# Will this change to a Trainium2 kernel pass its check?

The kernel runs 3 model parts in a row (pythia1b, helium, granmoe) on the 8 cores of one Trainium2 chip. It is written with Tile and Bass and kept as a source tree under src/, which a build step joins into one file. The check builds it, runs it in the instruction-level simulator with the race detector on, and compares the outputs with a reference. The source before the change passes.

## The change

~~~diff
--- a/src/common/arena.py
+++ b/src/common/arena.py
@@ -3,7 +3,7 @@
 from concourse import mybir
 BF16, F32 = mybir.dt.bfloat16, mybir.dt.float32
 WIDTH = {BF16: 2, F32: 4}
-PHASES = ("front", "qk", "attend", "up", "down_b", "down_a", "gate_up", "singles", "hdown", "decode", "final")
+PHASES = ("front", "qk", "attend", "up", "down_b", "down_a", "gate_up", "hdown", "decode", "final")
 ZONES = {"const": (0, 6656), "w1": (6656, 61568), "w2": (68224, 32768), "w3": (100992, 40960), "act": (141952, 70400)}
 TOTAL = 212736
 BANKS = 8
--- a/src/granmoe/attend.py
+++ b/src/granmoe/attend.py
@@ -52,6 +52,7 @@
         k.release(bank, ready)
 def mix(k, bank):
     k.bank(bank)
+    k.hold(k.pe, *k.values_made)
     out, p = k.a.f32(bank, P, 48), k.a["g_p"]
     for pair in range(PAIRS):
         for lane in range(LANES):
--- a/src/granmoe/body.py
+++ b/src/granmoe/body.py
@@ -2,15 +2,15 @@
 from src.common.kit import take
 from src.common.shapes import OWN
 from src.common.warm import warm_wide
-from src.granmoe import attend, finish, project
+from src.granmoe import attend, finish, prepare, project
 from src.helium import body as h_body
 from src.helium import finish as h_finish
 from src.pythia1b import finish as p_finish
 from src.pythia1b import second
-FILL = 2
+FILL = 1
 def decode(k, lane_1):
     k.act.preload_act_table_set("natural_log_exp_and_others")
-    late, lane_0 = second.down_late(k, (0, 1, 2, 3)), h_finish.fold_on_dve(k, 0)
+    late, lane_0 = second.down_late(k, (1, 2, 3)), h_finish.fold_on_dve(k, 0)
     squared = project.inputs(k, 6)
     take(lane_1)
     h_body.send_lane(k, 1)
@@ -18,17 +18,21 @@
     projected = project.products(k, 5)
     take(late, FILL)
     project.keep(k, 5, projected)
+    prepare.sort_values(k)
+    take(lane_0, 1)
     scored = attend.scores(k, 4)
-    powers = attend.powers(k, 4, attend.top(k, 4, scored))
+    found = attend.top(k, 4, scored)
+    take(lane_0, 1)
+    powers = attend.powers(k, 4, found)
     take(late)
     k.late_parts = k.now("act")
     take(lane_0)
+    attend.sums(k, (6, 5), powers)
+    mixed = attend.mix(k, 1)
     folded = h_finish.fold(k, 1, 0)
-    attend.sums(k, (6, 5), powers)
+    k.part_z = attend.output(k, 4, mixed)
     halves = [(slice(96 * n, 96 * n + 96), k.a[f"rows_h{n}"][:, :OWN]) for n in range(2)]
     k.pieces_h = to_rows(k, k.a["own_h"], halves, 2, ("act", "dve"), folded, k.folded_h)
-    mixed = attend.mix(k, 1)
-    k.part_z = attend.output(k, 4, mixed)
     finish.residual(k, 6)
 def late_rows(k):
     p_finish.open_late(k, (5, 0))
--- a/src/granmoe/load.py
+++ b/src/granmoe/load.py
@@ -1,12 +1,8 @@
 from src.common.shapes import P
 from src.granmoe.config import LANES
-STAGES = (slice(0, 8), slice(8, 14), slice(14, 22), slice(22, 24))
-def _past(k, name):
-    return k.ins["granmoe_" + name][:, 0].rearrange("b (p l) e -> p b (l e)", l=LANES)
-def keys(k):
-    return [("k_past", k.a["k_past"], _past(k, "k_past"))]
-def values(k):
-    return [(f"v_stage{n}", k.a[f"v_stage{n}"], _past(k, "v_past")[:, seqs]) for n, seqs in enumerate(STAGES)]
+def past(k, name, to):
+    source = k.ins["granmoe_" + name][:, 0].rearrange("b (p l) e -> p b (l e)", l=LANES)
+    return [(to, k.a[to], source)]
 def projections(k):
     loads = []
     for name, to in (("w_q", "g_wq"), ("w_k", "g_wk"), ("w_v", "g_wv")):
--- a/src/granmoe/plan.py
+++ b/src/granmoe/plan.py
@@ -4,10 +4,7 @@
 SMALL = 8192
 BUFFERS = [
     ("k_past", "act", 36864, (ROWS, SEQS, LANES * HEAD), BF16, "front", "down_b"),
-    ("v_stage0", "w1", 56832, (ROWS, 8, LANES * HEAD), BF16, "singles", "hdown"),
-    ("v_stage1", "act", 9216, (ROWS, 6, LANES * HEAD), BF16, "singles", "hdown"),
-    ("v_stage2", "act", 45056, (ROWS, 8, LANES * HEAD), BF16, "singles", "hdown"),
-    ("v_stage3", "act", 67712, (ROWS, 2, LANES * HEAD), BF16, "singles", "hdown"),
+    ("v_stage", "act", 36864, (ROWS, SEQS, LANES * HEAD), BF16, "hdown", "decode"),
     ("v_past", "w1", 44544, (ROWS, LANES, SEQS * HEAD), BF16, "hdown", "decode"),
     ("g_wq", "act", 49152, (P, TILES, 2 * HEAD), BF16, "front", "up"),
     ("g_wk", "act", 51200, (P, TILES, HEAD), BF16, "front", "up"),
--- a/src/granmoe/prepare.py
+++ b/src/granmoe/prepare.py
@@ -3,7 +3,6 @@
 from src.common.kit import ALU
 from src.common.shapes import P
 from src.granmoe.config import COLUMNS, HEAD, LANES, NEW, PAST, ROWS, SEQS, TILES
-from src.granmoe.load import STAGES
 from src.pythia1b.plan import GAIN_G
 GROUP = 3
 def constants(k):
@@ -42,12 +41,12 @@
     k.hold(k.pool, k.gate_up_done)
     k.parts_cleared = k.settle("pool", k.pool.memset(k.a["recv_z"], 0.0))
 def sort_values(k):
-    k.hold(k.dve, k.gate_up_done)
-    for n, seqs in enumerate(STAGES):
-        k.hold(k.dve, k.loaded[f"v_stage{n}"])
-        source = k.a[f"v_stage{n}"].rearrange("p b (l e) -> p l b e", l=LANES)
-        by_lane = k.a["v_past"].rearrange("p l (b e) -> p l b e", b=SEQS)[:, :, seqs, :]
-        k.values_made = k.done("dve", k.dve.tensor_copy(by_lane, source))
+    source, k.values_made = k.a["v_stage"].rearrange("p b (l e) -> p l b e", l=LANES), ()
+    for lane, engine in enumerate(("dve", "dve", "act", "act")):
+        on, copy = (k.dve, k.dve.tensor_copy) if engine == "dve" else (k.act, k.act.copy)
+        k.hold(on, k.loaded["v_stage"])
+        by_lane = k.a["v_past"][:, lane].rearrange("p (b e) -> p b e", b=SEQS)
+        k.values_made += (k.done(engine, copy(by_lane, source[:, lane])),)
 def _turned(k, w, outs):
     by_cos, by_sin = (k.a["f_tmp"][:, n, :].rearrange("p (d h e) -> p d h e", d=TILES, h=2) for n in range(2))
     k.hold(k.dve, k.now("dve"))
--- a/src/helium/body.py
+++ b/src/helium/body.py
@@ -39,7 +39,6 @@
         down.keep_part(k, d, bank, down.product(k, d, bank, range(6, 7) if d < 3 else range(7)), "act")
     k.folded_early = finish.fold_early(k, 4, opened)
     prepare.cross_output(k)
-    prepare.sort_values(k)
 def down_lane(k, lane):
     for n, d in enumerate(range(8 + lane, 16, 2)):
         bank = DOWN_BANKS[n % 4]
--- a/src/helium/plan.py
+++ b/src/helium/plan.py
@@ -2,17 +2,17 @@
 from src.common.shapes import HALF, P, TILES
 from src.helium.config import HIDDEN
 BUFFERS = [
-    ("w_gate", "w1", 0, (P, 8, 2 * HIDDEN), BF16, "attend", "singles"),
-    ("h_up_lo", "w1", 28160, (P, 6, 2 * HIDDEN), BF16, "attend", "singles"),
-    ("h_up_hi", "w1", 49280, (P, 2, 2 * HIDDEN), BF16, "down_b", "singles"),
+    ("w_gate", "w1", 0, (P, 8, 2 * HIDDEN), BF16, "attend", "gate_up"),
+    ("h_up_lo", "w1", 28160, (P, 6, 2 * HIDDEN), BF16, "attend", "gate_up"),
+    ("h_up_hi", "w1", 49280, (P, 2, 2 * HIDDEN), BF16, "down_b", "gate_up"),
     ("h_down", "w2", 0, (P, 7, 2048), BF16, "down_b", "hdown"),
     ("h_sq", "act", 21504, (P, 2, 8, HALF), BF16, "gate_up", "gate_up"),
-    ("h_in0", "act", 27648, (P, 8, HALF), BF16, "gate_up", "singles"),
-    ("h_in1", "act", 30720, (P, 8, HALF), BF16, "gate_up", "singles"),
+    ("h_in0", "act", 27648, (P, 8, HALF), BF16, "gate_up", "gate_up"),
+    ("h_in1", "act", 30720, (P, 8, HALF), BF16, "gate_up", "gate_up"),
     ("h_hid", "act", 0, (P, 7, HALF), BF16, "gate_up", "hdown"),
-    ("h_root", "act", 14336, (P, HALF), F32, "gate_up", "singles"),
-    ("h_tmp0", "act", 33792, (P, 2, HALF), F32, "gate_up", "singles"),
-    ("h_tmp1", "act", 35328, (P, 2, HALF), F32, "gate_up", "singles"),
+    ("h_root", "act", 14336, (P, HALF), F32, "gate_up", "gate_up"),
+    ("h_tmp0", "act", 33792, (P, 2, HALF), F32, "gate_up", "gate_up"),
+    ("h_tmp1", "act", 35328, (P, 2, HALF), F32, "gate_up", "gate_up"),
     ("send_h", "act", 21504, (P, TILES, HALF), BF16, "hdown", "decode"),
     ("send_x", "const", 5632, (P, 192), BF16, "hdown", "decode"),
     ("recv_h0", "act", 27648, (P, 8, HALF), BF16, "hdown", "decode"),
--- a/src/pythia1b/plan.py
+++ b/src/pythia1b/plan.py
@@ -28,16 +28,17 @@
     ("recv_b1", "act", 30720, (P, 8, HALF), BF16, "front", "down_a"),
     ("recv_y0", "act", 6144, (P, 8, HALF), BF16, "down_b", "gate_up"),
     ("recv_y1", "act", 9216, (P, 8, HALF), BF16, "down_b", "gate_up"),
-    ("send_early", "w1", 56832, (P, TILES, EARLY), BF16, "down_b", "gate_up"),
+    ("send_early", "w1", 56832, (P, TILES, EARLY), BF16, "down_b", "hdown"),
     ("recv_early", "act", 16896, (P, 8, 2 * EARLY), BF16, "down_b", "hdown"),
+    ("late_first", "act", 69504, (P, 6, LATE), BF16, "down_a", "hdown"),
     ("send_late", "w1", 26624, (P, TILES, LATE), BF16, "hdown", "decode"),
     ("recv_late", "w1", 42496, (P, 8, 2 * LATE), BF16, "hdown", "decode"),
     ("own_b", "const", 4096, (P, 2, HALF), BF16, "down_b", "decode"),
     ("own_early", "const", 4864, (P, 2, EARLY), BF16, "hdown", "decode"),
     ("fold_tmp", "act", 12288, (P, 2, 2 * EARLY), F32, "down_b", "decode"),
-    ("piece_b", "act", 67712, (96, 2, OWN), BF16, "down_a", "gate_up"),
+    ("piece_b", "act", 67712, (96, 2, OWN), BF16, "down_a", "hdown"),
     ("piece_early", "w1", 37376, (P, OWN), BF16, "hdown", "decode"),
-    ("rows_b", "act", 36864, (96, 2, 2048), BF16, "down_a", "singles"),
+    ("rows_b", "act", 36864, (96, 2, 2048), BF16, "down_a", "gate_up"),
     ("rows_early", "w1", 28672, (P, 2048), BF16, "hdown", "final"),
     ("rows_late", "w1", 32768, (LATE, 2048), BF16, "hdown", "final"),
     ("gains", "const", 0, (P, 88), F32, "front", "final"),
--- a/src/pythia1b/second.py
+++ b/src/pythia1b/second.py
@@ -1,10 +1,12 @@
 from src.common import exchange
 from src.common.exchange import arrival, both_lanes, lane_of
 from src.common.fold import to_rows
+from src.common.kit import take
 from src.common.shapes import EARLY, HALF
 from src.granmoe import prepare
 from src.pythia1b import finish, mlp
 RESIDUAL_BANK = 1
+LATE_FIRST = 6
 KEY_BANKS = (0, 2, 3, 4)
 EARLY_TOKENS, LATE_TOKENS = slice(0, EARLY), slice(EARLY, HALF)
 def up_first_half(k):
@@ -20,7 +22,8 @@
             d = 2 * i + lane
             mlp.down_tiles(k, [d], 1, slice(0, HALF), 4 + i % 4, k.a["send_b"][:, d : d + 1, :])
         exchange.scatter(k, f"part_b{lane}", lane_of(k.a["send_b"], lane), k.a[f"recv_b{lane}"], k.now("act"))
-    k.opened_b = finish.residual(k, "b", RESIDUAL_BANK)
+        if lane == 0:
+            k.opened_b = finish.residual(k, "b", RESIDUAL_BANK)
 def turn_keys(k):
     transposed = [prepare.transpose_keys(k, group, bank) for group, bank in enumerate(KEY_BANKS)]
     k.hold(k.dve, k.weights_folded)
@@ -30,7 +33,7 @@
     k.keys_made = (k.now("dve"), k.now("act"))
 def gather_half_b(k, lane):
     folded = finish.fold_b(k, lane, RESIDUAL_BANK, k.opened_b)
-    exchange.gather(k, f"y{lane}", k.a["own_b"][:, lane, :], k.a[f"recv_y{lane}"], folded, arrival(k, f"part_b{lane}"))
+    exchange.gather(k, f"y{lane}", k.a["own_b"][:, lane, :], k.a[f"recv_y{lane}"], folded, arrival(k, f"part_b{lane}"), k.keys_read)
     return folded
 def turn_half_b(k, bank):
     halves = [(slice(96 * n, 96 * n + 96), k.a["piece_b"][:, n, :]) for n in range(2)]
@@ -40,10 +43,17 @@
         mlp.down_tiles(k, [d, d + 1], 0, EARLY_TOKENS, (5, 6, 7, 4)[d // 2 % 4], k.a["send_early"][:, d : d + 2, :])
 def send_early(k):
     exchange.scatter(k, "part_early", both_lanes(k.a["send_early"]), k.a["recv_early"], k.now("act"), arrival(k, "y1"))
+def down_late_first(k, banks):
+    for bank, tiles in zip(banks, (range(0, 4), range(4, LATE_FIRST))):
+        take(mlp.down_steps(k, tiles, 0, LATE_TOKENS, bank, k.a["late_first"][:, tiles.start : tiles.stop, :], step=2))
+    k.late_first_made = k.now("act")
+def place_late_first(k):
+    k.hold(k.pool, k.gate_up_done, k.late_first_made)
+    k.late_placed = k.done("pool", k.pool.tensor_copy(k.a["send_late"][:, :LATE_FIRST, :], k.a["late_first"]))
 def down_late(k, banks):
-    for n, bank in enumerate(banks):
-        d = 4 * n
-        yield from mlp.down_steps(k, range(d, d + 4), 0, LATE_TOKENS, bank, k.a["send_late"][:, d : d + 4, :], step=2)
+    for d, bank in zip(range(LATE_FIRST, 16, 4), banks):
+        tiles = range(d, min(d + 4, 16))
+        yield from mlp.down_steps(k, tiles, 0, LATE_TOKENS, bank, k.a["send_late"][:, d : tiles.stop, :], step=2)
 def send_late(k, *after):
     exchange.scatter(k, "part_late", both_lanes(k.a["send_late"]), k.a["recv_late"], *after)
     k.down_done = k.now("pe")
--- a/src/schedule.py
+++ b/src/schedule.py
@@ -57,8 +57,8 @@
     section.finish("keys_t", k.keys_repeated)
     section.finish("recv_y0 recv_y1", k.h_in_ready[1, 7])
     section.finish("y_last", k.kept)
-    section.finish("v_past v_stage0 v_stage1 v_stage2 v_stage3", k.values_made)
     section.finish("recv_z", k.parts_cleared)
+    section.finish("send_late late_first", k.late_placed)
     section.finish("g_x g_mix", k.cleared)
     section.finish("x_own", k.small["rest"].now())
     section.finish("rows_2", k.small["biases"].now())
@@ -79,7 +79,8 @@
     vectors.load_gains(k)
     vectors.load_small(k)
     k.stream.feed(load.projections(k) + load.up(k) + load.out(k))
-    k.stream.feed(g_load.projections(k))
+    vectors.load_own(k)
+    k.stream.feed(g_load.projections(k) + g_load.past(k, "k_past", "k_past"))
     prompt.projections(k, prompt.front(k))
     k.stream.feed(h_load.gate(k) + h_load.up_low(k), k.k_filled)
     prompt.attention_and_up(k)
@@ -87,21 +88,17 @@
     project.clear(k)
     second.up_first_half(k)
     k.stream.feed(h_load.up_high(k), k.up_done)
-    vectors.load_own(k)
-    k.stream.feed(g_load.keys(k))
     second.down_second_half(k)
+    second.turn_keys(k)
     k.folded_b = [second.gather_half_b(k, lane) for lane in range(2)][-1]
-    second.down_early(k, range(0, 12, 2))
-    second.turn_keys(k)
     prepare.repeat_keys(k)
-    second.down_early(k, range(12, 16, 2))
+    second.down_early(k, range(0, 16, 2))
+    second.down_late_first(k, (5, 6))
     second.turn_half_b(k, second.RESIDUAL_BANK)
     halves = [row_transfer(k.a["piece_b"][:, n, :], k.a["rows_b"][:, n]) for n in range(2)]
+    exchange.to_root(k, [exchange.Job("rows_b", halves, (*k.pieces_b, arrival(k, "y1")))])
     second.send_early(k)
-    exchange.to_root(k, [exchange.Job("rows_b", halves, (*k.pieces_b, arrival(k, "part_early")))])
-    h_down = h_load.down(k)
-    k.stream.feed_beside_sends(h_down[:3], arrival(k, "y1"))
-    k.stream.feed(h_down[3:] + g_load.output(k), sent(k, "part_early"))
+    k.stream.feed(h_load.down(k) + g_load.output(k), arrival(k, "y1"), sent(k, "y1"), sent(k, "rows_b"))
     project.keep_residual(k)
     prepare.load_library(k)
     h_body.squares(k, 0)
@@ -109,15 +106,14 @@
 def layer_two(k):
     h_body.inputs(k)
     exchange.signal(k, "read", k.kept, *k.squared, k.h_in_ready[1, 7])
-    values = g_load.values(k)
-    k.stream.feed(values[:3], k.kept, *k.squared, k.h_in_ready[1, 7])
-    k.stream.feed(values[3:], sent(k, "rows_b"))
     h_body.gate_and_up(k)
     exchange.signal(k, "gated", k.gate_up_done)
     prepare.clear_parts(k)
+    second.place_late_first(k)
     h_body.down_first(k)
     exchange.gather(k, "x", k.a["send_x"], k.a["recv_x"], k.shared, arrival(k, "read"))
 def end_of_layer_two(k):
+    k.stream.feed(g_load.past(k, "v_past", "v_stage"))
     take(h_body.down_lane(k, 0))
     h_body.send_lane(k, 0)
     h_body.early_rows(k)
@@ -128,8 +124,8 @@
     take(lane_1, 2)
     g_body.decode(k, lane_1)
     second.send_late(k, k.late_parts, arrival(k, "gated"))
+    exchange.scatter(k, "part_z", k.a["g_part"].rearrange("p (s c) -> p s c", s=CORES), k.a["recv_part"], k.part_z, arrival(k, "x"))
     exchange.to_root(k, [from_first_columns(k, f"rows_h{n}", k.pieces_h[n]) for n in range(2)])
-    exchange.scatter(k, "part_z", k.a["g_part"].rearrange("p (s c) -> p s c", s=CORES), k.a["recv_part"], k.part_z, arrival(k, "x"))
     g_finish.sum_parts(k)
     g_body.late_rows(k)
     z = exchange.Job("z", [(lambda rank: k.a["recv_z"][:, rank, :], k.a["recv_z"][:, 0, :])], (k.z_summed,), from_root=False)
~~~

## Review

The diff retires tiles in src/schedule.py through section.finish, drops the v_stage line and adds send_late late_first ending at k.late_placed. This read is to show what the tiles of the arena wait for at their release, and which tiles that the change extends have no finish line.

~~~text
$ cat -n src/schedule.py | sed -n '1,75p'
1	from src.common import consts, exchange, store, vectors
2	from src.common.exchange import arrival, row_transfer, sent
3	from src.common.kit import take
4	from src.common.shapes import CORES, OWN
5	from src.granmoe import body as g_body
6	from src.granmoe import finish as g_finish
7	from src.granmoe import load as g_load
8	from src.granmoe import prepare
9	from src.granmoe import project
10	from src.helium import body as h_body
11	from src.helium import load as h_load
12	from src.pythia1b import load, norm, prompt, second
13	def run(k):
14	    with k.open("constants", ends=("pool",)):
15	        consts.emit(k)
16	        norm.constants(k)
17	        prepare.constants(k)
18	    with k.open("first") as section:
19	        layer_one(k)
20	        layer_two(k)
21	        finish_first(k, section)
22	        store.rows_landed(k, section, "rows_b")
23	    store.prompt_b(k)
24	    with k.open("second") as section:
25	        forget_first(k)
26	        end_of_layer_two(k)
27	        layer_three(k)
28	        store.rows_landed(k, section, "rows_early")
29	        section.finish("rows_h0", k.pieces_h[0])
30	        section.finish("rows_h1", k.pieces_h[1])
31	        section.finish("g_part recv_part", k.z_summed)
32	        section.finish("recv_z", k.z_summed)
33	        section.finish("g_rows", k.residual_kept)
34	        section.finish("rows_late", *k.pieces_late)
35	    store.prompt_early(k)
36	    stored(k, "rows_h0", store.helium_0)
37	    stored(k, "rows_h1", store.helium_1)
38	    stored(k, "rows_late", store.prompt_late)
39	    with k.open("final"):
40	        g_finish.rows(k)
41	        exchange.all_sent(k)
42	    store.decoded(k)
43	def finish_first(k, section):
44	    section.finish("hid_b", k.keys_read)
45	    section.finish("h_hid h_root h_tmp0 h_tmp1", k.joined[6])
46	    section.finish("h_down w_o w_down recv_x", k.now("pe"))
47	    for bank in k.banks[:4]:
48	        section.finish(f"bank{bank.number}", *bank.free)
49	    section.finish("x w_v w_q w_k h_a h_m w_up", k.up_done)
50	    section.finish("w_gate h_up_lo h_up_hi h_in0 h_in1 recv_b0 recv_b1", k.gate_up_done)
51	    section.finish("k_past", k.keys_read)
52	    section.finish("hid_a", k.hid_ready[0, 7])
53	    section.finish("mix_t", k.mixed)
54	    section.finish("own_b", k.folded_b)
55	    section.finish("own_early fold_tmp recv_early", k.folded_early)
56	    section.finish("f_q f_k f_v", k.weights_folded)
57	    section.finish("keys_t", k.keys_repeated)
58	    section.finish("recv_y0 recv_y1", k.h_in_ready[1, 7])
59	    section.finish("y_last", k.kept)
60	    section.finish("v_past v_stage0 v_stage1 v_stage2 v_stage3", k.values_made)
61	    section.finish("recv_z", k.parts_cleared)
62	    section.finish("g_x g_mix", k.cleared)
63	    section.finish("x_own", k.small["rest"].now())
64	    section.finish("rows_2", k.small["biases"].now())
65	    section.finish("g_wo", k.output_crossed)
66	    section.finish("send_h send_x", k.now("act"))
67	    section.finish_others(k.gate_up_done)
68	def forget_first(k):
69	    k.hid_ready, k.joined = {key: None for key in k.hid_ready}, [None] * 7
70	    k.mixed = k.folded_early = k.keys_repeated = k.cleared = k.kept = k.parts_cleared = None
71	def stored(k, rows, out):
72	    with k.open(rows) as section:
73	        store.rows_landed(k, section, rows)
74	    out(k)
75	def layer_one(k):
~~~

Lines 43 to 67 give marks for many tiles by name, and line 67 calls finish_others with k.gate_up_done; send_early, piece_b and rows_b are not named there, while line 22 passes rows_b to rows_landed. The diff deletes the singles phase in src/common/arena.py, so this read asks how phases place tiles.

~~~text
$ cat -n src/common/arena.py | sed -n '1,70p'
1	import math
2	from contextlib import contextmanager
3	from concourse import mybir
4	BF16, F32 = mybir.dt.bfloat16, mybir.dt.float32
5	WIDTH = {BF16: 2, F32: 4}
6	PHASES = ("front", "qk", "attend", "up", "down_b", "down_a", "gate_up", "singles", "hdown", "decode", "final")
7	ZONES = {"const": (0, 6656), "w1": (6656, 61568), "w2": (68224, 32768), "w3": (100992, 40960), "act": (141952, 70400)}
8	TOTAL = 212736
9	BANKS = 8
10	class Buffer:
11	    def __init__(self, name, zone, offset, shape, dtype, first, last):
12	        self.name, self.shape, self.dtype = name, shape, dtype
13	        self.bytes = math.prod(shape[1:]) * WIDTH[dtype]
14	        self.start = ZONES[zone][0] + offset
15	        self.span = range(PHASES.index(first), PHASES.index(last) + 1)
16	        assert offset % 32 == 0 and offset + self.bytes <= ZONES[zone][1], f"{name}: does not fit its zone"
17	    def clashes(self, other):
18	        bytes_meet = self.start < other.start + other.bytes and other.start < self.start + self.bytes
19	        return bytes_meet and self.span.start < other.span.stop and other.span.start < self.span.stop
20	class Arena:
21	    def __init__(self, nc, base, banks, plans):
22	        self.nc, self.base, self.bank = nc, base, banks
23	        self.buffers = {}
24	        for plan in plans:
25	            for row in plan:
26	                new = Buffer(*row)
27	                assert new.name not in self.buffers, f"{new.name}: placed twice"
28	                for old in self.buffers.values():
29	                    assert not new.clashes(old), f"{new.name} and {old.name} share bytes in one phase"
30	                self.buffers[new.name] = new
31	        self.tensors, self.touched = {}, set()
32	    def __getitem__(self, name):
33	        self.touched.add(name)
34	        return self.whole(name)
35	    def whole(self, name):
36	        if name.startswith("bank"):
37	            return self.bank[int(name[4:])][:, :]
38	        if name not in self.tensors:
39	            b = self.buffers[name]
40	            self.tensors[name] = self.nc.alloc_sbuf_tensor_at(name, list(b.shape), b.dtype, offset=self.base + b.start)
41	        return self.tensors[name][tuple(slice(None) for _ in self.buffers[name].shape)]
42	    def f32(self, bank, parts, *dims):
43	        self.touched.add(f"bank{bank}")
44	        flat = self.bank[bank][:parts, : math.prod(dims)]
45	        return _shaped(flat, dims)
46	    def bf16(self, bank, parts, *dims):
47	        self.touched.add(f"bank{bank}")
48	        n = math.prod(dims)
49	        flat = self.bank[bank][:parts, : (n + 1) // 2].bitcast(BF16)
50	        return _shaped(flat[:, :n], dims)
51	def _shaped(flat, dims):
52	    if len(dims) == 1:
53	        return flat
54	    names = "abcd"[: len(dims)]
55	    pattern = f"p ({' '.join(names)}) -> p {' '.join(names)}"
56	    return flat.rearrange(pattern, **dict(zip(names[1:], dims[1:])))
57	@contextmanager
58	def open_arena(nc, plans):
59	    from contextlib import ExitStack
60	    with ExitStack() as stack:
61	        base = -(-nc.sbuf_base // 32) * 32
62	        stack.enter_context(nc.sbuf_tensor("arena_slab", [128, TOTAL // 4], F32))
63	        banks = [stack.enter_context(nc.psum_tensor(f"bank{b}", [128, 512], F32)) for b in range(BANKS)]
64	        yield Arena(nc, base, banks, plans)
~~~

The finish lines above name tiles but no bytes. The diff moves v_stage to act 36864, adds late_first at act 69504 and lengthens send_early, so this grep asks which tiles of the zones act and w1 live from down_a onward and at which offsets they lie.

~~~text
$ grep -rnE '"(act|w1)", [0-9]+, .*"(down_a|gate_up|singles|hdown|decode|final)"\)|^(LATE|EARLY|HALF|OWN|HEAD|SEQS|LANES|ROWS|P|TILES)\b.*=' src
src/common/shapes.py:1:P = 128
src/common/shapes.py:5:HALF = 192
src/common/shapes.py:6:EARLY, LATE = 128, 64
src/common/shapes.py:7:TILES = 16
src/common/shapes.py:8:OWN = 256
src/pythia1b/config.py:2:HEAD = 256
src/pythia1b/config.py:7:ROWS = 3
src/pythia1b/config.py:8:LANES = 8
src/pythia1b/spread.py:5:EARLY = 6
src/pythia1b/plan.py:14:    ("hid_a", "act", 3072, (P, 8, HALF), BF16, "up", "decode"),
src/pythia1b/plan.py:22:    ("mix_t", "act", 15360, (P, 2, T), BF16, "attend", "decode"),
src/pythia1b/plan.py:25:    ("x_own", "act", 66176, (P, 3, OWN), BF16, "front", "decode"),
src/pythia1b/plan.py:26:    ("send_b", "act", 21504, (P, TILES, HALF), BF16, "down_b", "down_a"),
src/pythia1b/plan.py:27:    ("recv_b0", "act", 27648, (P, 8, HALF), BF16, "front", "down_a"),
src/pythia1b/plan.py:28:    ("recv_b1", "act", 30720, (P, 8, HALF), BF16, "front", "down_a"),
src/pythia1b/plan.py:29:    ("recv_y0", "act", 6144, (P, 8, HALF), BF16, "down_b", "gate_up"),
src/pythia1b/plan.py:30:    ("recv_y1", "act", 9216, (P, 8, HALF), BF16, "down_b", "gate_up"),
src/pythia1b/plan.py:31:    ("send_early", "w1", 56832, (P, TILES, EARLY), BF16, "down_b", "gate_up"),
src/pythia1b/plan.py:32:    ("recv_early", "act", 16896, (P, 8, 2 * EARLY), BF16, "down_b", "hdown"),
src/pythia1b/plan.py:33:    ("send_late", "w1", 26624, (P, TILES, LATE), BF16, "hdown", "decode"),
src/pythia1b/plan.py:34:    ("recv_late", "w1", 42496, (P, 8, 2 * LATE), BF16, "hdown", "decode"),
src/pythia1b/plan.py:37:    ("fold_tmp", "act", 12288, (P, 2, 2 * EARLY), F32, "down_b", "decode"),
src/pythia1b/plan.py:38:    ("piece_b", "act", 67712, (96, 2, OWN), BF16, "down_a", "gate_up"),
src/pythia1b/plan.py:39:    ("piece_early", "w1", 37376, (P, OWN), BF16, "hdown", "decode"),
src/pythia1b/plan.py:40:    ("rows_b", "act", 36864, (96, 2, 2048), BF16, "down_a", "singles"),
src/pythia1b/plan.py:41:    ("rows_early", "w1", 28672, (P, 2048), BF16, "hdown", "final"),
src/pythia1b/plan.py:42:    ("rows_late", "w1", 32768, (LATE, 2048), BF16, "hdown", "final"),
src/pythia1b/plan.py:46:    ("rows_2", "act", 68736, (15, OWN), BF16, "front", "decode"),
src/pythia1b/plan.py:47:    ("pick_biases", "act", 69248, (3, P), BF16, "front", "decode"),
src/granmoe/config.py:1:SEQS = 24
src/granmoe/config.py:4:LANES = 4
src/granmoe/config.py:5:ROWS = 80
src/granmoe/config.py:8:HEAD = 64
src/granmoe/config.py:10:TILES = 8
src/granmoe/config.py:15:OWN = 32
src/granmoe/plan.py:7:    ("v_stage0", "w1", 56832, (ROWS, 8, LANES * HEAD), BF16, "singles", "hdown"),
src/granmoe/plan.py:8:    ("v_stage1", "act", 9216, (ROWS, 6, LANES * HEAD), BF16, "singles", "hdown"),
src/granmoe/plan.py:9:    ("v_stage2", "act", 45056, (ROWS, 8, LANES * HEAD), BF16, "singles", "hdown"),
src/granmoe/plan.py:10:    ("v_stage3", "act", 67712, (ROWS, 2, LANES * HEAD), BF16, "singles", "hdown"),
src/granmoe/plan.py:11:    ("v_past", "w1", 44544, (ROWS, LANES, SEQS * HEAD), BF16, "hdown", "decode"),
(63 lines in all)
~~~

Lines 17 to 29 of arena.py assert that no two tiles of one phase share bytes, while piece_b, rows_b and v_stage change in span; the order behind each phase rests on the code. The diff makes gather_half_b wait for k.keys_read and gates rows_b on arrival y1, so this read asks what gather, arrival, sent and to_root wait for and count.

~~~text
$ cat -n src/common/exchange.py | sed -n '1,80p'
1	from typing import NamedTuple
2	from concourse.libnrt import PhysicalAddress
3	from concourse.replica_groups import get_dma_mask_from_physical, logical_to_physical_core_id
4	from src.common.order import Mark
5	from src.common.shapes import CORES, OWN
6	NODE_CORES, ALL_ENGINES = 128, 16
7	class Port:
8	    def __init__(self, k, name):
9	        self.arrived, self.sent = (k.tc.alloc_semaphore(f"{kind}_{name}") for kind in ("arrived", "sent"))
10	        self.total, self.own = 0, k.pool.remote_dma_broadcast_local_sem_inc
11	def _open(k, name, after):
12	    port = k.ports[name] = Port(k, name)
13	    k.hold(k.pool, *after)
14	    return port
15	def _send(k, name, out, in_, after, **pattern):
16	    port = _open(k, name, after)
17	    inst = k.pool.remote_dma_broadcast_einops(out, in_, port.arrived, port.sent, **pattern)
18	    port.total = inst.ins.remote_sem_inc()
19	class Job(NamedTuple):
20	    name: str
21	    transfers: list
22	    after: tuple
23	    from_root: bool = True
24	def to_root(k, jobs):
25	    ports = [Port(k, job.name) for job in jobs]
26	    for port, job in zip(ports, jobs):
27	        senders = range(0 if job.from_root else 1, CORES)
28	        port.total, port.own = sum(_engines(r) for r in senders) * len(job.transfers), ALL_ENGINES * len(job.transfers)
29	        k.ports[job.name] = port
30	    for arm in k.pool.switch_core_id(n=NODE_CORES):
31	        rank = arm.logical % CORES
32	        root = PhysicalAddress.from_phys(logical_to_physical_core_id(arm.logical - rank))
33	        mask = get_dma_mask_from_physical(arm.pa.phys, root.phys)
34	        assert mask.bit_count() == _engines(rank)
35	        for port, job in zip(ports, jobs):
36	            for mark in job.after:
37	                k.pool.wait_ge(mark.sem, mark.value)
38	            sent = 0
39	            if rank or job.from_root:
40	                for to, source in job.transfers:
41	                    k.pool.remote_dma(to(rank), source, port.arrived, port.sent, root.pnc, root.rid, mask)
42	                    sent += _engines(rank)
43	            if rank:
44	                k.pool.sem_inc(port.arrived, port.total)
45	            if sent < port.own:
46	                k.pool.sem_inc(port.sent, port.own - sent)
47	def all_sent(k):
48	    for name in k.ports:
49	        k.hold(k.pool, sent(k, name))
50	def _engines(rank):
51	    return ALL_ENGINES if rank < CORES // 2 else 8
52	def arrival(k, name):
53	    return Mark(k.ports[name].arrived, k.ports[name].total, None)
54	def sent(k, name):
55	    return Mark(k.ports[name].sent, k.ports[name].own, None)
56	def signal(k, name, *after):
57	    port = _open(k, name, after)
58	    inst = k.pool.remote_sem_update_broadcast(port.arrived, port.sent)
59	    port.total = inst.ins.remote_sem_inc()
60	def scatter(k, name, send, recv, *after):
61	    _send(k, name, recv, send, after, rearrange="R p S t -> S p R t")
62	def lane_of(ap, lane):
63	    return ap.rearrange("p (i j) t -> p j i t", j=2)[:, lane]
64	def both_lanes(ap):
65	    return ap.rearrange("p (i j) t -> p i (j t)", j=2)
66	def gather(k, name, mine, every, *after):
67	    _send(k, name, every, mine, after, repeat="R p f -> S p R f")
68	def row_transfer(piece, rows):
69	    return lambda rank: rows[:, rank * OWN : (rank + 1) * OWN], piece
~~~

The diff replaces feed_beside_sends by one feed that waits for sent y1 and sent rows_b, so this read asks which queue and semaphores the stream in src/common/stream.py uses.

~~~text
$ cat -n src/common/stream.py | sed -n '1,60p'
1	from src.common.order import Count
2	SLOTS = 8
3	SHORT = 1024
4	class Stream:
5	    def __init__(self, k):
6	        self.k, self.next = k, 0
7	        self.slots = [Count(k, f"stream_{n}", step=16) for n in range(SLOTS)]
8	    def load(self, queue, name, out, in_, *after, **dma):
9	        k, slot = self.k, self.slots[self.next % SLOTS]
10	        self.next += 1
11	        k.hold(queue, *after)
12	        if slot.value:
13	            k.hold(queue, slot.now())
14	        k.loaded[name] = slot.mark(queue.dma_start(out=out, in_=in_, **dma))
15	    def marks(self, name):
16	        return [mark for part, mark in self.k.loaded.items() if part.rstrip("0123456789") == name]
17	    def feed(self, loads, *after, **dma):
18	        for name, out, in_ in loads:
19	            self.load(self.k.sp, name, out, in_, *after, **dma)
20	    def feed_beside_sends(self, loads, *after):
21	        self.feed(loads, *after, max_dma_last_dim=SHORT)
~~~

Line 13 and lines 36 to 37 of exchange.py make the Pool wait for the marks of a send, and stream.py lines 8 to 14 hold a slot on its previous load. Open hazards: v_stage over rows_b while prompt_b is stored, v_past over the up weights, banks 5 and 6, values_made, load_own counts. Where are open, finish, rows_landed and prompt_b defined?

~~~text
$ grep -rnE 'def (open|finish|finish_others|rows_landed|prompt_b|hold|done|settle|now|bank|release|take|load_own|load_small|down_steps|down_tiles|transpose_keys|repeat_keys|fold_b|residual)\b|small\[|keys_read|values_made|weights_folded|w_down"|"rows_b' src
src/main.py:14:        "pythia1b_w_up": COLUMNS, "pythia1b_b_up": VECTOR, "pythia1b_w_down": ROWS, "pythia1b_b_down": VECTOR,
src/main.py:15:        "helium_w_gate": COLUMNS, "helium_w_up": COLUMNS, "helium_w_down": ROWS,
src/schedule.py:22:        store.rows_landed(k, section, "rows_b")
src/schedule.py:44:    section.finish("hid_b", k.keys_read)
src/schedule.py:51:    section.finish("k_past", k.keys_read)
src/schedule.py:56:    section.finish("f_q f_k f_v", k.weights_folded)
src/schedule.py:60:    section.finish("v_past v_stage0 v_stage1 v_stage2 v_stage3", k.values_made)
src/schedule.py:63:    section.finish("x_own", k.small["rest"].now())
src/schedule.py:64:    section.finish("rows_2", k.small["biases"].now())
src/schedule.py:99:    halves = [row_transfer(k.a["piece_b"][:, n, :], k.a["rows_b"][:, n]) for n in range(2)]
src/schedule.py:101:    exchange.to_root(k, [exchange.Job("rows_b", halves, (*k.pieces_b, arrival(k, "part_early")))])
src/schedule.py:114:    k.stream.feed(values[3:], sent(k, "rows_b"))
src/common/kit.py:20:    def open(self, name, ends=("pe", "act", "dve")):
src/common/kit.py:22:    def hold(self, engine, *marks):
src/common/kit.py:24:    def done(self, engine, inst):
src/common/kit.py:26:    def settle(self, engine, inst):
src/common/kit.py:30:    def now(self, engine):
src/common/kit.py:32:    def bank(self, number):
src/common/kit.py:35:    def release(self, number, *marks):
src/common/kit.py:37:def take(steps, n=99):
src/common/order.py:14:    def now(self):
src/common/order.py:25:    def finish(self, names, *marks):
src/common/order.py:28:    def finish_others(self, mark):
src/common/order.py:72:def hold(k, engine, marks):
src/common/vectors.py:18:            k.small[group].mark(k.act.dma_start(out=out, in_=in_))
src/common/vectors.py:19:def load_small(k):
src/common/vectors.py:21:        k.small["biases"].mark(k.sp.dma_start(out=out, in_=in_))
src/common/vectors.py:23:        k.small["biases"].mark(k.sp.dma_start(out=k.a["row_trig"][:, n, :], in_=k.ins["granmoe_" + name][:, :]))
src/common/vectors.py:26:        k.small["trig"].mark(k.sp.dma_start(out=k.a["trig_raw"][:, n], in_=v))
src/common/vectors.py:27:def load_own(k):
src/common/vectors.py:31:    k.small["rest"].mark(k.sp.dma_start(out=k.a["x_own"], in_=own))
src/common/vectors.py:43:    k.hold(k.pe, k.small["gains"].now())
src/common/vectors.py:52:    k.hold(k.pe, k.small["biases"].now())
src/common/vectors.py:71:    k.hold(k.dve, k.small["trig"].now())
src/common/store.py:4:def rows_landed(k, section, rows, *more):
src/common/store.py:10:def prompt_b(k):
src/common/store.py:11:    _rows(k, k.outs[0][HALF:, :].rearrange("(n p) d -> p n d", p=96), k.a["rows_b"])
src/pythia1b/mlp.py:39:        parts.append((f"w_down{f // 2}", k.hid_ready[half, f], k.a["w_down"][:, f, :], k.a[HIDDEN_OF[half]][:, f, tokens]))
src/pythia1b/mlp.py:45:def down_steps(k, tiles, half, tokens, bank, send, step):
src/pythia1b/mlp.py:55:def down_tiles(k, tiles, half, tokens, bank, send):
(58 lines in all)
~~~

The grep placed finish and hold in src/common/order.py lines 14 to 72, prompt_b in src/common/store.py lines 4 to 11, and load_own in vectors.py line 27; lines past the fortieth stayed unseen. This read asks how a section claims its touched tiles and what a tile without a finish line waits for.

~~~text
$ cat -n src/common/order.py | sed -n '1,80p'
1	from typing import NamedTuple
2	ENGINES = ("pe", "act", "dve", "pool", "sp")
3	class Mark(NamedTuple):
4	    sem: object
5	    value: int
6	    section: str | None
7	class Count:
8	    def __init__(self, k, name, step=1):
9	        self.k, self.sem, self.step, self.value = k, k.tc.alloc_semaphore(name), step, 0
10	    def mark(self, inst):
11	        inst.then_inc(self.sem, self.step)
12	        self.value += self.step
13	        return self.now()
14	    def now(self):
15	        return Mark(self.sem, self.value, self.k.section.name)
16	class Bank:
17	    def __init__(self, number):
18	        self.number, self.free = number, ()
19	class Past(dict):
20	    def __missing__(self, name):
21	        return None
22	class Section:
23	    def __init__(self, k, name, ends):
24	        self.k, self.name, self.ends, self.finished = k, name, ends, {}
25	    def finish(self, names, *marks):
26	        for name in names.split():
27	            self.finished[name] = marks
28	    def finish_others(self, mark):
29	        rest = [name for name in self.k.a.touched if name not in self.finished and not name.startswith("bank")]
30	        self.finish(" ".join(rest), mark)
31	    def finish_loads(self, names):
32	        for name in names.split():
33	            self.finished[name] = self.k.stream.marks(name)
34	    def __enter__(self):
35	        k = self.k
36	        assert k.section is None
37	        k.section, k.seen = self, {}
38	        for count in k.all_counts():
39	            count.value = 0
40	        for bank in k.banks:
41	            bank.free = ()
42	        k.a.touched.clear()
43	        k.loaded = Past()
44	        self.done = {}
45	        k.tc.no_sync_barrier()
46	        self.critical = k.tc.tile_critical(name=self.name, done=self.done)
47	        self.critical.__enter__()
48	        return self
49	    def __exit__(self, kind, value, trace):
50	        k = self.k
51	        if kind is None:
52	            self.list_done()
53	        k.section = None
54	        stop = self.critical.__exit__(kind, value, trace)
55	        if kind is None:
56	            k.tc.no_sync_barrier()
57	        return stop
58	    def list_done(self):
59	        k = self.k
60	        ends = [k.counts[name].now() for name in self.ends if k.counts[name].value]
61	        lists = {(m.sem, m.value): [] for marks in self.finished.values() for m in marks}
62	        free = {f"bank{b.number}": b.free for b in k.banks}
63	        for name in sorted(k.a.touched):
64	            marks = self.finished.get(name) or free.get(name) or ends
65	            for mark in marks:
66	                assert mark.section == self.name, f"{name}: finished at a mark of section {mark.section}"
67	                lists.setdefault((mark.sem, mark.value), []).append(k.a.whole(name))
68	        for c in k.all_counts():
69	            if c.value:
70	                lists.setdefault((c.sem, c.value), [])
71	        self.done.update(lists)
72	def hold(k, engine, marks):
73	    for mark in marks:
74	        if mark is None:
75	            continue
76	        assert mark.section in (None, k.section.name), f"a mark of section {mark.section} is waited for in {k.section.name}"
77	        key = (id(engine), id(mark.sem))
78	        if k.seen.get(key, 0) < mark.value:
79	            engine.wait_ge(mark.sem, mark.value)
80	            k.seen[key] = mark.value
~~~

Lines 44 to 71 of order.py showed that a touched tile without a mark goes to the engine ends, and __enter__ hands tile_critical the dict that list_done fills. The schedule hunk sends part_z ahead of rows_h, losing the wait for pieces_h. Where do recv_part and other tiles that begin in hdown, decode or final lie?

~~~text
$ grep -rnE '(BF16|F32), "(hdown|decode|final)", "' src
src/pythia1b/plan.py:33:    ("send_late", "w1", 26624, (P, TILES, LATE), BF16, "hdown", "decode"),
src/pythia1b/plan.py:34:    ("recv_late", "w1", 42496, (P, 8, 2 * LATE), BF16, "hdown", "decode"),
src/pythia1b/plan.py:36:    ("own_early", "const", 4864, (P, 2, EARLY), BF16, "hdown", "decode"),
src/pythia1b/plan.py:39:    ("piece_early", "w1", 37376, (P, OWN), BF16, "hdown", "decode"),
src/pythia1b/plan.py:41:    ("rows_early", "w1", 28672, (P, 2048), BF16, "hdown", "final"),
src/pythia1b/plan.py:42:    ("rows_late", "w1", 32768, (LATE, 2048), BF16, "hdown", "final"),
src/granmoe/plan.py:11:    ("v_past", "w1", 44544, (ROWS, LANES, SEQS * HEAD), BF16, "hdown", "decode"),
src/granmoe/plan.py:21:    ("recv_part", "w1", 38400, (P, 8, OWN), BF16, "hdown", "final"),
src/granmoe/plan.py:22:    ("recv_z", "w1", 38912, (P, 8, OWN), F32, "hdown", "final"),
src/granmoe/plan.py:28:    ("g_sq", "w1", SMALL + 512, (P, TILES, SEQS), BF16, "hdown", "decode"),
src/granmoe/plan.py:29:    ("g_root", "w1", SMALL + 896, (P, SEQS), F32, "hdown", "decode"),
src/granmoe/plan.py:30:    ("g_mask", "w1", SMALL + 992, (P, PAIRS, 2, 2), F32, "hdown", "decode"),
src/granmoe/plan.py:31:    ("g_q", "w1", SMALL + 1184, (P, PAIRS, 2, 2), BF16, "hdown", "decode"),
src/granmoe/plan.py:32:    ("g_ktmp", "w1", SMALL + 1280, (P, PAIRS, 2), F32, "hdown", "decode"),
src/granmoe/plan.py:33:    ("g_v", "w1", SMALL + 1376, (P, SEQS), F32, "hdown", "decode"),
src/granmoe/plan.py:34:    ("g_top", "w1", SMALL + 1472, (P, 2, 48), F32, "hdown", "decode"),
src/granmoe/plan.py:35:    ("g_diff", "w1", SMALL + 1856, (P, LANES, 48), F32, "hdown", "decode"),
src/granmoe/plan.py:36:    ("g_p", "w1", SMALL + 2624, (P, LANES, 48), BF16, "hdown", "decode"),
src/granmoe/plan.py:37:    ("g_tmp", "w1", SMALL + 3008, (P, 3, 48), F32, "hdown", "decode"),
src/granmoe/plan.py:39:    ("g_part", "w1", SMALL + 3584, (P, 256), BF16, "hdown", "final"),
src/granmoe/plan.py:40:    ("g_rows", "w1", SMALL + 4096, (P, 256), F32, "hdown", "final"),
src/granmoe/plan.py:41:    ("g_out", "w1", SMALL + 5120, (P, 256), BF16, "hdown", "final"),
src/helium/plan.py:16:    ("send_h", "act", 21504, (P, TILES, HALF), BF16, "hdown", "decode"),
src/helium/plan.py:17:    ("send_x", "const", 5632, (P, 192), BF16, "hdown", "decode"),
src/helium/plan.py:18:    ("recv_h0", "act", 27648, (P, 8, HALF), BF16, "hdown", "decode"),
src/helium/plan.py:19:    ("recv_h1", "act", 30720, (P, 8, HALF), BF16, "hdown", "decode"),
src/helium/plan.py:20:    ("recv_x", "act", 6144, (P, 8, 192), BF16, "hdown", "decode"),
src/helium/plan.py:22:    ("own_h", "act", 14336, (P, 2, HALF), BF16, "decode", "decode"),
src/helium/plan.py:23:    ("rows_h0", "w1", 0, (96, 2048), BF16, "hdown", "final"),
src/helium/plan.py:24:    ("rows_h1", "w1", 4096, (96, 2048), BF16, "hdown", "final"),
~~~

recv_part lies at w1 38400, inside old h_up_lo bytes, and v_stage at act 36864 meets rows_b, which starts at 36864 too. Lines 45 to 56 of order.py hand a section to tile_critical and its done map. This grep asks where the libraries describe how a critical section waits for earlier users of overlapping bytes.

~~~text
$ grep -rnE 'tile_critical|no_sync_barrier|alloc_sbuf_tensor_at' docs
(library or docs, not printed)
~~~

The grep pointed to lines 118 to 179 of docs/trainium-docs/programming-models/02-tile.md for critical sections, done maps and aliases. This read asks what waits at section entry for a store still reading rows_b before the v_stage load.

~~~text
$ cat -n docs/trainium-docs/programming-models/02-tile.md | sed -n '116,182p'
(library or docs, not printed)
~~~

The Tile page says that with done= an instruction of a body waits for what came before on the tensors it uses, and a remote DMA for what came before on any tensor that the body uses; at a body's edges, tensors that alloc_sbuf_tensor_at put on common bytes under two names are ordered as aliases; between the instructions of one body Tile puts no waits. Still open: late_first's earlier tenants, keys tiles written earlier, keys_read's setter, rows_b's finish. Who lies at high act offsets, and who sets these marks?

~~~text
$ grep -rnE '"act", [56][0-9]{4}|^ +\("(keys|k_rep|g_k|g_wo|hid_b|w_o|w_down)|keys_read|weights_folded|keys_repeated|_rows\(k|finish\(rows|opened_b|"rest"|values_made =|def transpose_keys' src
src/schedule.py:44:    section.finish("hid_b", k.keys_read)
src/schedule.py:51:    section.finish("k_past", k.keys_read)
src/schedule.py:56:    section.finish("f_q f_k f_v", k.weights_folded)
src/schedule.py:57:    section.finish("keys_t", k.keys_repeated)
src/schedule.py:63:    section.finish("x_own", k.small["rest"].now())
src/schedule.py:70:    k.mixed = k.folded_early = k.keys_repeated = k.cleared = k.kept = k.parts_cleared = None
src/schedule.py:123:    h_body.early_rows(k)
src/schedule.py:134:    g_body.late_rows(k)
src/common/kit.py:16:        self.small = {name: Count(self, "small_" + name, step=16) for name in ("gains", "trig", "biases", "rest")}
src/common/vectors.py:9:def _rows(k, groups):
src/common/vectors.py:17:        for out, in_ in _rows(k, rows):
src/common/vectors.py:20:    for out, in_ in _rows(k, LATER):
src/common/vectors.py:31:    k.small["rest"].mark(k.sp.dma_start(out=k.a["x_own"], in_=own))
src/common/fold.py:16:def to_rows(k, own, pieces, bank, engines, *ready):
src/common/store.py:7:    section.finish(rows, k.done("sp", k.sp.nop()))
src/common/store.py:8:def _rows(k, out, rows):
src/common/store.py:11:    _rows(k, k.outs[0][HALF:, :].rearrange("(n p) d -> p n d", p=96), k.a["rows_b"])
src/common/store.py:13:    _rows(k, k.outs[0][:EARLY, :], k.a["rows_early"])
src/common/store.py:15:    _rows(k, k.outs[0][EARLY:HALF, :], k.a["rows_late"])
src/common/store.py:17:    _rows(k, k.outs[1][:96, :], k.a["rows_h0"])
src/common/store.py:19:    _rows(k, k.outs[1][96:, :], k.a["rows_h1"])
src/common/norms.py:14:def scale_rows(k, rows, mean, root, *ready):
src/pythia1b/norm.py:9:    return scale_rows(k, k.a["x"][:, n, :], k.a["moments"][:, n, 0:1], k.a["norm_scale"][:, n : n + 1], rooted)
src/pythia1b/plan.py:11:    ("w_o", "w3", 0, (P, 2, 2048), BF16, "front", "decode"),
src/pythia1b/plan.py:12:    ("w_down", "w3", 8192, (P, 8, 2048), BF16, "front", "decode"),
src/pythia1b/plan.py:13:    ("hid_b", "act", 0, (P, 8, HALF), BF16, "attend", "down_b"),
src/pythia1b/plan.py:25:    ("x_own", "act", 66176, (P, 3, OWN), BF16, "front", "decode"),
src/pythia1b/plan.py:38:    ("piece_b", "act", 67712, (96, 2, OWN), BF16, "down_a", "gate_up"),
src/pythia1b/plan.py:46:    ("rows_2", "act", 68736, (15, OWN), BF16, "front", "decode"),
src/pythia1b/plan.py:47:    ("pick_biases", "act", 69248, (3, P), BF16, "front", "decode"),
src/pythia1b/finish.py:13:    k.hold(k.pe, k.small["rest"].now())
src/pythia1b/second.py:16:    k.weights_folded = k.now("dve")
src/pythia1b/second.py:23:    k.opened_b = finish.residual(k, "b", RESIDUAL_BANK)
src/pythia1b/second.py:26:    k.hold(k.dve, k.weights_folded)
src/pythia1b/second.py:27:    k.hold(k.act, k.weights_folded)
src/pythia1b/second.py:32:    folded = finish.fold_b(k, lane, RESIDUAL_BANK, k.opened_b)
src/pythia1b/second.py:37:    k.pieces_b = to_rows(k, k.a["own_b"], halves, bank, ("act", "act"), k.folded_b)
src/granmoe/body.py:29:    k.pieces_h = to_rows(k, k.a["own_h"], halves, 2, ("act", "dve"), folded, k.folded_h)
src/granmoe/body.py:33:def late_rows(k):
src/granmoe/project.py:55:    k.hold(k.dve, k.keys_repeated)
(57 lines in all)
~~~

store.py line 7 finishes landed rows at an SP mark, and second.py line 16 sets weights_folded before turn_keys uses it; high act tiles shown are x_own, piece_b, rows_2, pick_biases, but the list was cut, and no keys_read setter appeared. Which tiles precede late_first, where is keys_read set, and how does down_steps step?

~~~text
$ grep -rnE '"act", ([3-7][0-9]{4}|[A-Z]).*"(up|down_b|down_a|gate_up|decode)"\)|keys_read = |keys_read, |keys_repeated = k|def (transpose_keys|repeat_keys|down_steps)|loaded\["k_past|\bstep\b|\("keys|v_past"\]' src
src/schedule.py:57:    section.finish("keys_t", k.keys_repeated)
src/schedule.py:70:    k.mixed = k.folded_early = k.keys_repeated = k.cleared = k.kept = k.parts_cleared = None
src/common/kit.py:16:        self.small = {name: Count(self, "small_" + name, step=16) for name in ("gains", "trig", "biases", "rest")}
src/common/stream.py:7:        self.slots = [Count(k, f"stream_{n}", step=16) for n in range(SLOTS)]
src/common/order.py:8:    def __init__(self, k, name, step=1):
src/common/order.py:9:        self.k, self.sem, self.step, self.value = k, k.tc.alloc_semaphore(name), step, 0
src/common/order.py:11:        inst.then_inc(self.sem, self.step)
src/common/order.py:12:        self.value += self.step
src/common/consts.py:15:def diagonal(k, ap, shift, value, step=1):
src/common/consts.py:16:    return k.pool.affine_select(out=ap, in_=ap, pattern=[[-step, ap.shape[-1]]], base=-shift, channel_multiplier=1, compare_op=OPS.not_equal, fill=value)
src/pythia1b/mlp.py:45:def down_steps(k, tiles, half, tokens, bank, send, step):
src/pythia1b/mlp.py:53:        if n % step == step - 1:
src/pythia1b/plan.py:25:    ("x_own", "act", 66176, (P, 3, OWN), BF16, "front", "decode"),
src/pythia1b/plan.py:28:    ("recv_b1", "act", 30720, (P, 8, HALF), BF16, "front", "down_a"),
src/pythia1b/plan.py:38:    ("piece_b", "act", 67712, (96, 2, OWN), BF16, "down_a", "gate_up"),
src/pythia1b/plan.py:46:    ("rows_2", "act", 68736, (15, OWN), BF16, "front", "decode"),
src/pythia1b/plan.py:47:    ("pick_biases", "act", 69248, (3, P), BF16, "front", "decode"),
src/pythia1b/finish.py:15:    for step in steps:
src/pythia1b/finish.py:16:        j, n, rows, at = step
src/pythia1b/finish.py:18:        tokens, last = out[:, j, at : at + rows.stop - rows.start], step == steps[-1]
src/pythia1b/finish.py:19:        inst = k.pe.matmul(tokens, x, k.a["ident"][rows, rows], start=step == steps[0], stop=last, skip_group_check=True)
src/pythia1b/second.py:46:        yield from mlp.down_steps(k, range(d, d + 4), 0, LATE_TOKENS, bank, k.a["send_late"][:, d : d + 4, :], step=2)
src/granmoe/plan.py:6:    ("k_past", "act", 36864, (ROWS, SEQS, LANES * HEAD), BF16, "front", "down_b"),
src/granmoe/plan.py:12:    ("g_wq", "act", 49152, (P, TILES, 2 * HEAD), BF16, "front", "up"),
src/granmoe/plan.py:13:    ("g_wk", "act", 51200, (P, TILES, HEAD), BF16, "front", "up"),
src/granmoe/plan.py:14:    ("g_wv", "act", 52224, (P, TILES, HEAD), BF16, "front", "up"),
src/granmoe/plan.py:15:    ("f_tmp", "act", 53248, (P, 2, TILES * HEAD), F32, "front", "up"),
src/granmoe/plan.py:17:    ("keys_t", "act", 49152, (P, PAIRS, COLUMNS), BF16, "down_b", "decode"),
src/granmoe/plan.py:18:    ("f_q", "act", 57984, (P, TILES, 2, 2 * HEAD), BF16, "front", "decode"),
src/granmoe/plan.py:19:    ("f_k", "act", 62080, (P, TILES, 2 * HEAD), BF16, "front", "decode"),
src/granmoe/plan.py:20:    ("f_v", "act", 64128, (P, TILES, 2 * HEAD), BF16, "front", "decode"),
src/granmoe/prepare.py:17:    k.settle("pool", diagonal(k, pick, NEW, 1.0, step=0))
src/granmoe/prepare.py:18:def transpose_keys(k, group, bank):
src/granmoe/prepare.py:20:    k.hold(k.pe, k.loaded["k_past"])
src/granmoe/prepare.py:29:    k.keys_read = k.done("pe", last)
src/granmoe/prepare.py:36:def repeat_keys(k):
src/granmoe/prepare.py:38:    k.keys_repeated = k.done("pool", k.pool.tensor_copy(k.a["keys_t"][:, :, PAST:], k.a["keys_t"][:, :, : COLUMNS - PAST]))
src/granmoe/prepare.py:49:        by_lane = k.a["v_past"].rearrange("p l (b e) -> p l b e", b=SEQS)[:, :, seqs, :]
src/granmoe/attend.py:58:            v, weights = k.a["v_past"][:, lane, P * pair : P * (pair + 1)], p[:ROWS, lane, 4 * pair : 4 * pair + 4]
src/helium/plan.py:19:    ("recv_h1", "act", 30720, (P, 8, HALF), BF16, "hdown", "decode"),
~~~

keys_read is set at prepare.py line 29 inside transpose_keys, so turn_keys sets it before gather_half_b reads it; g_wq (to up) and keys_t (from down_b) start at act 49152; second.py line 46 passes step=2 to down_steps, whose bank waits stayed unread.

## Verdict

1. v_stage now shares act 36864 with rows_b and k_past (plans). Before, the stages avoided rows_b; the feed of the first three held k.kept, that of the fourth sent rows_b. Now the load is in section second; by the Tile page, an instruction of a body with done= waits for what came before on the tensors it uses, and at the body's edges aliases that alloc_sbuf_tensor_at placed on shared bytes under different names (arena.py 40) are ordered too, so prompt_b's store (store.py 11), the landed mark (store.py 7) and keys_read cover it. This weighs most and likely holds.
2. rows_b overwrites k_past on the root. Before, arrival part_early guarded it. Now y1 is sent after keys_read, set in prepare.py 29 by turn_keys, which now runs first; to_root holds arrival y1 (exchange.py 36-37). Closed.
3. turn_keys writes keys_t over g_wq, g_wk, g_wv and f_tmp earlier; second.py 16 sets weights_folded, and 26 and 27 hold it. Closed.
4. v_past lies on h_up_lo and h_up_hi bytes; gate_up_done finishes h_up_lo and h_up_hi (schedule.py 50). mix now holds all four copies. Closed.
5. late_first ends at 70272 (69504 plus 6*64*2), under 70400; pick_biases ends at 69504 (69248 plus 128*2). place_late_first holds gate_up_done and late_first_made. Closed.
6. part_z goes before rows_h: recv_part at w1 38400 lies on h_up_lo; arrival x likely follows each core's gate_up.
7. x_own has one group rest, waited at finish.py 13. Closed.
8. Open: the bank waits of mlp.down_steps and mix, g_wo's place and the tenants before it. Both likely hold.

Forecast: passes.

## The check

~~~text
tile_stack_pythia1b_helium_granmoe.py: 42 modules, 1724 lines
Relative error of output 0 in the simulator: 4.123e-03
Relative error of output 1 in the simulator: 4.885e-03
Relative error of output 2 in the simulator: 4.939e-03
1 passed
~~~

## What the pass rests on

The check passed with relative errors from 4.123e-03 to 4.939e-03, which does not show which order carried the change. The rows_b job's arrival y1 is the likely carrier, because rows_b overwrites the root's k_past. Do lines 12 to 50 of second.py show another order between the root's key transposes and pieces_b on the other cores?

~~~text
$ cat -n src/pythia1b/second.py | sed -n '12,60p'
12	def up_first_half(k):
13	    for f, bank in enumerate((6, 7, 4, 5, 1, 0, 2, 3)):
14	        mlp.gelu(k, f, 0, bank, mlp.up(k, f, 0, bank))
15	    k.up_done = k.now("pe")
16	    for _ in prepare.fold_weights(k):
17	        pass
18	    k.weights_folded = k.now("dve")
19	def down_second_half(k):
20	    for lane in range(2):
21	        for i in range(8):
22	            d = 2 * i + lane
23	            mlp.down_tiles(k, [d], 1, slice(0, HALF), 4 + i % 4, k.a["send_b"][:, d : d + 1, :])
24	        exchange.scatter(k, f"part_b{lane}", lane_of(k.a["send_b"], lane), k.a[f"recv_b{lane}"], k.now("act"))
25	        if lane == 0:
26	            k.opened_b = finish.residual(k, "b", RESIDUAL_BANK)
27	def turn_keys(k):
28	    transposed = [prepare.transpose_keys(k, group, bank) for group, bank in enumerate(KEY_BANKS)]
29	    k.hold(k.dve, k.weights_folded)
30	    k.hold(k.act, k.weights_folded)
31	    for group, bank in enumerate(KEY_BANKS):
32	        prepare.keep_keys(k, group, bank, transposed[group], ("dve", "act")[group % 2])
33	    k.keys_made = (k.now("dve"), k.now("act"))
34	def gather_half_b(k, lane):
35	    folded = finish.fold_b(k, lane, RESIDUAL_BANK, k.opened_b)
36	    exchange.gather(k, f"y{lane}", k.a["own_b"][:, lane, :], k.a[f"recv_y{lane}"], folded, arrival(k, f"part_b{lane}"), k.keys_read)
37	    return folded
38	def turn_half_b(k, bank):
39	    halves = [(slice(96 * n, 96 * n + 96), k.a["piece_b"][:, n, :]) for n in range(2)]
40	    k.pieces_b = to_rows(k, k.a["own_b"], halves, bank, ("act", "act"), k.folded_b)
41	def down_early(k, tiles):
42	    for d in tiles:
43	        mlp.down_tiles(k, [d, d + 1], 0, EARLY_TOKENS, (5, 6, 7, 4)[d // 2 % 4], k.a["send_early"][:, d : d + 2, :])
44	def send_early(k):
45	    exchange.scatter(k, "part_early", both_lanes(k.a["send_early"]), k.a["recv_early"], k.now("act"), arrival(k, "y1"))
46	def down_late_first(k, banks):
47	    for bank, tiles in zip(banks, (range(0, 4), range(4, LATE_FIRST))):
48	        take(mlp.down_steps(k, tiles, 0, LATE_TOKENS, bank, k.a["late_first"][:, tiles.start : tiles.stop, :], step=2))
49	    k.late_first_made = k.now("act")
50	def place_late_first(k):
51	    k.hold(k.pool, k.gate_up_done, k.late_first_made)
52	    k.late_placed = k.done("pool", k.pool.tensor_copy(k.a["send_late"][:, :LATE_FIRST, :], k.a["late_first"]))
53	def down_late(k, banks):
54	    for d, bank in zip(range(LATE_FIRST, 16, 4), banks):
55	        tiles = range(d, min(d + 4, 16))
56	        yield from mlp.down_steps(k, tiles, 0, LATE_TOKENS, bank, k.a["send_late"][:, d : tiles.stop, :], step=2)
57	def send_late(k, *after):
58	    exchange.scatter(k, "part_late", both_lanes(k.a["send_late"]), k.a["recv_late"], *after)
59	    k.down_done = k.now("pe")
~~~

The schedule calls down_second_half, which sends part_b1, ahead of turn_keys, and line 36 of second.py holds k.keys_read for the send of y1, so pieces_b on another core follow the root's part_b1 but not its key transposes. Without arrival y1 in the rows_b job, does the check still find an order between these transposes and the incoming rows?

rows_b and k_past both start at act 36864. The root's PE reads k_past in turn_keys, and gather_half_b holds k.keys_read before y1 is sent. The wait for arrival y1 in the rows_b job carries that mark to each sending core. Without it the job holds only the sender's own pieces_b, which depend on part_b0 and part_b1; the root's sends of both do not hold its transposes. Rows from another core could then land on the root's k_past while PE reads it, with nothing to order the two, so the race detector should report a data race.

~~~diff
--- a/src/schedule.py
+++ b/src/schedule.py
@@ -96,7 +96,7 @@
     second.down_late_first(k, (5, 6))
     second.turn_half_b(k, second.RESIDUAL_BANK)
     halves = [row_transfer(k.a["piece_b"][:, n, :], k.a["rows_b"][:, n]) for n in range(2)]
-    exchange.to_root(k, [exchange.Job("rows_b", halves, (*k.pieces_b, arrival(k, "y1")))])
+    exchange.to_root(k, [exchange.Job("rows_b", halves, k.pieces_b)])
     second.send_early(k)
     k.stream.feed(h_load.down(k) + g_load.output(k), arrival(k, "y1"), sent(k, "y1"), sent(k, "rows_b"))
     project.keep_residual(k)
~~~

Data race: the detector should report RaceCondition on worker 1, the root, between a remote write of rows_b and a PE read of k_past in the key transposes.

~~~text
tile_stack_pythia1b_helium_granmoe.py: 42 modules, 1724 lines
E   concourse.bass_interp.WorkerRaceCondition: Worker process crashed during simulation: 1 (exit code 1)
E   Worker 1 raised bass_rust.RaceCondition: Multi-core race on timed_kernel/rows_b_1741: prior op issued by core 0, current op issued by core 2 (detected on core 0)
E   WRITE(timed_kernel/rows_b_1741) without proper synchronization with prior op READ(timed_kernel/k_past_209) which is core 0 PE instruction #706, but this WRITE is only synchronized with core 0 PE instructions through #697.
E   Prior Instruction I-1345 :  PE Matmult out=[dt.bfloat16@bank0_set+320:[[1024, 64], [1, 80]]] in=[dt.bfloat16@timed_kernel/ident_97_set:[[128, 80], [1, 80]], dt.bfloat16@timed_kernel/k_past_209_set+512:[[6144, 80], [1, 64]]] start_tensor_calc=True stop_tensor_calc=True is_transpose=True tile_size=(128, 64) tile_position=(0, 0)  layer=timed_kernel
E   Current Instruction I-1785 :  PL RemoteDMAHostgenTriggerAnt wait:S[count_act]>=84 out=[dt.bfloat16@timed_kernel/rows_b_1741_set+512:[[4096, 96], [1, 256]]] in=[dt.bfloat16@timed_kernel/piece_b_1732_set:[[512, 96], [1, 256]]] local_sem_update=SyncUpdate(sync_type='semaphore', id=127, ant_name='sent_rows_b', update_mode='sem-add-imm', update_value=16, update_reg=None) dma_engine_masks=[65535] alu_ops=[0] n_srcs=[1] n_dsts=[1] dst_core_ids=[4] dst_routing_ids=[0] dst_write_sems=[126] dst_write_sem_names=['arrived_rows_b'] src_core_ids=[256] src_read_sems=[256] src_read_sem_names=['']  layer=timed_kernel
E   Prior READ AP: PhysicalAccessPattern(ap=[[6144, 80], [1, 64]], offset=512, dtype=dt.bfloat16, dynamic_ap_info=None, memref='timed_kernel/k_past_209', memsetref='timed_kernel/k_past_209_set', shape_register=None, bass_ap=None)
E   Current WRITE AP: PhysicalAccessPattern(ap=[[4096, 96], [1, 256]], offset=512, dtype=dt.bfloat16, dynamic_ap_info=None, memref='timed_kernel/rows_b_1741', memsetref='timed_kernel/rows_b_1741_set', shape_register=None, bass_ap=None)
E   Shadow view of prior READ:1001
E   Shadow view of current WRITE:1250
E   Prior Instruction Traceback:
E     File "test_sim_stack_pythia1b_helium_granmoe.py", line 1161, in test_tile_stack_pythia1b_helium_granmoe
E       _rtest()
E     File "test_sim_stack_pythia1b_helium_granmoe.py", line 867, in test_tile_stack_pythia1b_helium_granmoe
E       _ret = tile_stack_pythia1b_helium_granmoe_kernel(tc, ins, outs)
E     File "src/main.py:23, in tile_stack_pythia1b_helium_granmoe_kernel
E       schedule__run(k)
E     File "src/schedule.py:19, in schedule__run
E       schedule__layer_one(k)
E     File "src/schedule.py:92, in schedule__layer_one
E       pythia1b_second__turn_keys(k)
E     File "src/pythia1b/second.py:28, in pythia1b_second__turn_keys
E       transposed = [granmoe_prepare__transpose_keys(k, group, bank) for group, bank in enumerate(pythia1b_second__KEY_BANKS)]
E     File "src/granmoe/prepare.py:27, in granmoe_prepare__transpose_keys
E       last = k.pe.transpose(half, keys, k.a["ident"][:granmoe_config__ROWS, :granmoe_config__ROWS])
E   Current Instruction Traceback:
E     File "test_sim_stack_pythia1b_helium_granmoe.py", line 1161, in test_tile_stack_pythia1b_helium_granmoe
E       _rtest()
E     File "test_sim_stack_pythia1b_helium_granmoe.py", line 867, in test_tile_stack_pythia1b_helium_granmoe
E       _ret = tile_stack_pythia1b_helium_granmoe_kernel(tc, ins, outs)
E     File "src/main.py:23, in tile_stack_pythia1b_helium_granmoe_kernel
E       schedule__run(k)
E     File "src/schedule.py:19, in schedule__run
E       schedule__layer_one(k)
E     File "src/schedule.py:99, in schedule__layer_one
E       common_exchange__to_root(k, [common_exchange__Job("rows_b", halves, k.pieces_b)])
E     File "src/common/exchange.py:41, in common_exchange__to_root
E       k.pool.remote_dma(to(rank), source, port.arrived, port.sent, root.pnc, root.rid, mask)
1 failed
~~~

## Why

In the changed src/schedule.py the rows_b job waits for pieces_b and arrival y1. The tiles rows_b and k_past both start at act 36864. The change moves turn_keys ahead of gather_half_b, whose send of y1 now holds k.keys_read, set by transpose_keys in src/granmoe/prepare.py. With arrival y1 removed from the job, the run failed with RaceCondition: a write of rows_b issued by core 2 met core 0's PE read of k_past, instruction #706, while synchronized with that PE only through #697. The runs do not isolate the hold of k.keys_read, the placing of v_stage, the hold in mix or place_late_first.

In both passing versions the rows_b job waited for an arrival (part_early, then y1) whose send the schedule places behind turn_keys; in the changed version with pieces_b alone, the rows raced with the root's transposes.

Read before the verdict: src/schedule.py:1-75, src/common/arena.py:1-70, src/common/exchange.py:1-80, src/common/stream.py:1-60, src/common/order.py:1-80, docs/trainium-docs/programming-models/02-tile.md:116-182.
